# Will this change to a Trainium2 kernel pass its check?

The kernel runs 4 model parts in a row (lintf, samvit, mingru, tinystar) on the 8 cores of one Trainium2 chip. It is written with Tile and Bass and kept as a source tree under src/, which a build step joins into one file. The check builds it, runs it in the instruction-level simulator with the race detector on, and compares the outputs with a reference. The source before the change passes.

## The change

~~~diff
--- a/src/lintf/mix.py
+++ b/src/lintf/mix.py
@@ -24,7 +24,8 @@
     t, bank = p.t, p.bank[6]
     out = bank.ap[:, 0:260]
     m = chain(p, out, [(t("ident"), t("l.states")[:, s, :]) for s in range(8)], [states.there, bank.free])
-    return p.act.after(m).copy(t("l.state").rearrange("p j f -> p (j f)"), out)
+    bank.free = p.act.after(m).copy(t("l.state").rearrange("p j f -> p (j f)"), out)
+    return bank.free
 def ratio(p, q, state):
     t, pair = p.t, p.pairs[0]
     for par in range(2):
--- a/src/lintf/mlp.py
+++ b/src/lintf/mlp.py
@@ -31,5 +31,6 @@
     hid = up_gelu(p, t("l.hid"), t("l.h2T"), t("l.up"), t("l.cols"), C.BIAS_UP, (0, 1, 2, 3), h2, [p.stream.mark("l.up0", "l.up1", "l.up2", "l.up3")] * 4, plain=True)
     steps = [(t("l.hid")[:, j, :], t("l.down")[:, j, :], hid[j], p.stream.mark(f"l.down{j // 8}")) for j in range(16)]
     m = chain(p, bank.ap, [bias_row(p, t("l.rows"), C.ROW_DOWN, ALL, 128)] + steps, bank.free, part="next")
-    return p.dve.after(m).tensor_copy(t("l.pair")[:, 1, :], bank.ap)
+    bank.free = p.dve.after(m).tensor_copy(t("l.pair")[:, 1, :], bank.ap)
+    return bank.free
 
--- a/src/samvit/attend.py
+++ b/src/samvit/attend.py
@@ -14,13 +14,13 @@
 def prepare(p):
     t = p.t
     p.act.engine.preload_act_table(FN.Exp)
-    p.dve.tensor_scalar(t("s.half")[:2, :], t("s.rows")[:2, :], 0.5, None, ALU.mult)
+    p.dve.after(p.stream.mark("s.rows")).tensor_scalar(t("s.half")[:2, :], t("s.rows")[:2, :], 0.5, None, ALU.mult)
     for par, b in enumerate((EVEN, ODD)):
-        chain(p, p.bank[b].ap[:, 0:384], [(t("flip"), t("s.hank")[:, par::2, :])], part="first")
-def norm(p, side):
+        chain(p, p.bank[b].ap[:, 0:384], [(t("flip"), t("s.hank")[:, par::2, :])], [p.bank[b].free, p.stream.mark("s.hank")], part="first")
+def norm(p, side, rows):
     t, cols = p.t, p.t("s.cols")
     x = t("l.pair")[:, bass.ds(side, 1), :]
-    root = statistics(p, x, [(slice(None), c) for c in C.CHUNKS], t("stat"), t("mean"), t("root")[:, 0:1], C.EPS, None)
+    root = statistics(p, x, [(slice(None), c) for c in C.CHUNKS], t("stat"), t("mean"), t("root")[:, 0:1], C.EPS, rows)
     xn = centred(p, t("s.xn")[:, 0:512].rearrange("p (a f) -> p a f", a=1), x, t("mean"), t("root")[:, 0:1], root)
     p.dve.tensor_copy(t("s.x"), x)
     spin(p, 4, 3)
@@ -39,16 +39,16 @@
     for j in range(3):
         s = slice(j * 128, j * 128 + 128)
         qb, kb = p.bank[Q_BANKS[j]], p.bank[K_BANKS[j]]
-        q = chain(p, qb.ap[:, 0:128], cols_by(t("s.hT"), t("s.wq"), s), [hT, qb.free])
+        q = chain(p, qb.ap[:, 0:128], cols_by(t("s.hT"), t("s.wq"), s), [hT, p.stream.mark("s.wq"), qb.free])
         q = p.dve.after(q).tensor_scalar(t("s.qT")[:, j, :], qb.ap[:, 0:128], cols[:, C.BIAS_Q + j : C.BIAS_Q + j + 1], C.SCALE, ALU.add, ALU.mult)
-        k = chain(p, kb.ap[:, 0:128], cols_by(t("s.hT"), t("s.wk"), s), kb.free)
+        k = chain(p, kb.ap[:, 0:128], cols_by(t("s.hT"), t("s.wk"), s), [p.stream.mark("s.wk"), kb.free])
         k = p.act.after(k).activation(t("s.kT")[:, j, :], kb.ap[:, 0:128], FN.Identity, bias=cols[:, C.BIAS_K + j : C.BIAS_K + j + 1])
         qb.free, kb.free = q, k
-    v = chain(p, vb.ap[:, 0:384], rows_by(t("s.hT"), t("s.wv"), slice(0, 384)) + [bias_row(p, t("s.rows"), C.ROW_V, slice(0, 384), 128)])
+    v = chain(p, vb.ap[:, 0:384], rows_by(t("s.hT"), t("s.wv"), slice(0, 384)) + [bias_row(p, t("s.rows"), C.ROW_V, slice(0, 384), 128)], [p.stream.mark("s.wv", "s.rows"), vb.free])
     v = p.dve.after(v).tensor_copy(t("s.v"), vb.ap[:, 0:384].rearrange("p (h f) -> p h f", h=6))
     vb.free = v
     p.stream.through("s.up2", after=hT[0])
     return [q, k], v
-def stage(p, side):
-    return project(p, norm(p, side))
+def stage(p, side, rows):
+    return project(p, norm(p, side, rows))
 
--- a/src/samvit/mlp.py
+++ b/src/samvit/mlp.py
@@ -15,7 +15,7 @@
         cols = C.COLS[c]
         steps = [(t("ident"), x[:, C.CHUNKS[c]]), bias_row(p, t("s.rows"), C.ROW_O, cols, 128)]
         steps += [(t("s.mT")[:, k, :], t("s.own")[:, k, cols], mT) for k in range(3)]
-        chain(p, out, steps, [p.bank[2].free, p.bank[3].free], part="first")
+        chain(p, out, steps, [p.bank[2].free, p.bank[3].free, p.stream.mark("s.own")], part="first")
 def projected(p, heads):
     t = p.t
     other = t("s.other").rearrange("p (k r) -> p k r", k=3)
--- a/src/schedule.py
+++ b/src/schedule.py
@@ -45,7 +45,7 @@
         p.stream.add(l_loads.batches(p))
         side = nc.vector.snap(nc.vector.partition_id() // 4)
         p.gathered = slots.gathered(p)
-        with p.section("lintf"):
+        with p.section("stack"):
             p.stream.through("l.rows2")
             core = nc.sync.partition_id()
             fill(p, core)
@@ -55,13 +55,12 @@
             states = exchange.gather(p, "states", t("l.states"), t("l.mine").rearrange("p j f -> p (j f)"), mine)
             p.stream.through("s.rows", after=states.here)
             y = l_mlp.stage(p, l_mix.stage(p, k, states))
-            warm.spin(p, 0, 10)
+            s_attend.ahead(p)
+            s_attend.prepare(p)
+            warm.spin(p, 0, 6)
             rows = exchange.swap(p, "rows", t("l.pair")[:, 0, :], t("l.pair")[:, 1, :], y)
             p.stream.through("s.far", after=rows.here)
-        with p.section("samvit_mingru_tinystar"):
-            s_attend.ahead(p)
-            s_attend.prepare(p)
-            qk, v = s_attend.stage(p, side)
+            qk, v = s_attend.stage(p, side, [y, rows.there])
             folds = m_windows.prepare(p)
             mT = s_scores.stage(p, qk, v)
             heads = exchange.swap(p, "heads", t("s.other"), t("s.mT").rearrange("p j r -> p (j r)"), mT)
~~~

## Review

The diff merges the two sections of src/schedule.py into one named "stack" and moves the samvit ahead and prepare calls before the rows swap. This look asks what the section context, the order of calls around the hunk, and the later stages in src/schedule.py are, so that the order on each engine can be compared before and after.

~~~text
$ cat -n src/schedule.py | sed -n '1,80p'
1	from contextlib import ExitStack
2	from src.common import consts, exchange, outputs, slots, warm
3	from src.common.isa import ALU, FN
4	from src.common.program import Program
5	from src.lintf import attend as l_attend
6	from src.lintf import loads as l_loads
7	from src.lintf import mix as l_mix
8	from src.lintf import mlp as l_mlp
9	from src.lintf import plan as l_plan
10	from src.mingru import loads as m_loads
11	from src.mingru import mlp as m_mlp
12	from src.mingru import plan as m_plan
13	from src.mingru import scan as m_scan
14	from src.mingru import windows as m_windows
15	from src.samvit import attend as s_attend
16	from src.samvit import loads as s_loads
17	from src.samvit import mlp as s_mlp
18	from src.samvit import plan as s_plan
19	from src.samvit import scores as s_scores
20	from src.tinystar import attend as t_attend
21	from src.tinystar import keys as t_keys
22	from src.tinystar import loads as t_loads
23	from src.tinystar import mlp as t_mlp
24	from src.tinystar import plan as t_plan
25	from src.tinystar import query as t_query
26	from src.tinystar import total as t_total
27	PLAN = [*consts.PLAN, *slots.PLAN, *l_plan.PLAN, *s_plan.PLAN, *m_plan.PLAN, *t_plan.PLAN]
28	def fill(p, core):
29	    first, second = s_loads.batches(p, core)
30	    m_own, m_late = m_loads.batches(p)
31	    vec, kn, vn, t_first, t_late = t_loads.batches(p, core)
32	    small, gates, wo = m_own[:1], m_own[1:4], m_own[4:]
33	    gate, up, down = m_late
34	    for batches in (first, second, gates, [kn], small, [vec], [gate, up], wo, [down], t_first, [vn], t_late):
35	        p.stream.add(batches)
36	def ahead(p):
37	    ready = m_scan.ahead(p)
38	    t_query.ahead(p)
39	    p.dve.after(p.stream.mark("t.vec")).tensor_scalar(p.t("t.eighth"), p.t("t.rows")[0:2, :], 0.125, None, ALU.mult)
40	    return ready
41	def run(tc, ins, outs):
42	    with ExitStack() as stack, tc.manual_schedule():
43	        p = Program(tc, ins, outs, PLAN, stack)
44	        t, nc = p.t, p.nc
45	        p.stream.add(l_loads.batches(p))
46	        side = nc.vector.snap(nc.vector.partition_id() // 4)
47	        p.gathered = slots.gathered(p)
48	        with p.section("lintf"):
49	            p.stream.through("l.rows2")
50	            core = nc.sync.partition_id()
51	            fill(p, core)
52	            consts.make(p)
53	            nc.gpsimd.remote_dma_hostgen_rebase()
54	            k, mine = l_attend.stage(p)
55	            states = exchange.gather(p, "states", t("l.states"), t("l.mine").rearrange("p j f -> p (j f)"), mine)
56	            p.stream.through("s.rows", after=states.here)
57	            y = l_mlp.stage(p, l_mix.stage(p, k, states))
58	            warm.spin(p, 0, 10)
59	            rows = exchange.swap(p, "rows", t("l.pair")[:, 0, :], t("l.pair")[:, 1, :], y)
60	            p.stream.through("s.far", after=rows.here)
61	        with p.section("samvit_mingru_tinystar"):
62	            s_attend.ahead(p)
63	            s_attend.prepare(p)
64	            qk, v = s_attend.stage(p, side)
65	            folds = m_windows.prepare(p)
66	            mT = s_scores.stage(p, qk, v)
67	            heads = exchange.swap(p, "heads", t("s.other"), t("s.mT").rearrange("p j r -> p (j r)"), mT)
68	            p.stream.through("s.down1", after=heads.here)
69	            s_mlp.early(p, mT)
70	            part = s_mlp.stage(p, heads)
71	            exchange.to_first(p, "y0", [(p.gathered["y0"], t("l.pair")[:, 1, :])], None)
72	            halves = exchange.scatter(p, "halves", t("s.halves"), t("s.part"), part, "R (m S j) c -> S (R m j) c", m=4, j=4)
73	            p.stream.through("m.gate", after=halves.here)
74	            p.act.engine.preload_act_table(FN.Silu)
75	            piece, y1 = m_windows.stage(p, folds, halves.there)
76	            pieces = exchange.gather(p, "pieces", t("m.pieces"), t("m.piece").rearrange("p k r -> p (k r)"), piece)
77	            p.stream.through("m.wo", after=pieces.here)
78	            ready = ahead(p)
79	            t_keys.turn(p, range(0, 12), (4, 5, 6, 7), t_keys.double(p))
80	            warm.spin(p, 1, 4)
~~~

src/schedule.py lines 41 to 80 show one section ending after the rows swap and the samvit calls at lines 62 and 63 after that end. The name p.section at line 48 comes from Program in src/common/program.py (import at line 4). What does a section do at its end: which engines wait, and which bank state or clock is reset?

~~~text
$ cat -n src/common/program.py | sed -n '1,80p'
1	from contextlib import contextmanager
2	from src.common.arena import Arena
3	from src.common.lanes import EPOCH, Lane
4	from src.common.stream import Stream
5	class Bank:
6	    def __init__(self, ap):
7	        self.ap, self.free = ap, None
8	class Program:
9	    def __init__(self, tc, ins, outs, plan, stack):
10	        self.tc, self.nc = tc, tc.nc
11	        nc = tc.nc
12	        self.ins = {k: v[tuple(slice(None) for _ in v.shape)] for k, v in ins.items()}
13	        self.outs = [v[:, :] for v in outs]
14	        engines = dict(pe=nc.tensor, act=nc.scalar, dve=nc.vector, pool=nc.gpsimd)
15	        self.lanes = {k: Lane(k, e, tc.alloc_semaphore("lane_" + k)) for k, e in engines.items()}
16	        self.pe, self.act, self.dve, self.pool = (self.lanes[k] for k in engines)
17	        self.arena = Arena(tc, plan, stack)
18	        self.pairs = self.arena.pairs
19	        self.bank = [Bank(self.pairs[i // 2][:, i % 2, :]) for i in range(8)]
20	        self.stream = Stream(self)
21	        self.entered = False
22	    def t(self, name):
23	        return self.arena.ap(name)
24	    @contextmanager
25	    def section(self, name):
26	        done = {}
27	        EPOCH[0] += 1
28	        with self.tc.tile_critical(name=name, done=done):
29	            for lane in self.lanes.values():
30	                lane.begin()
31	            for bank in self.bank:
32	                bank.free = None
33	            self.stream.begin()
34	            self.foreign = []
35	            yield
36	            self.stream.finish(done)
37	            for sem, count, ap in self.foreign:
38	                done.setdefault((sem, count), []).append(whole(ap))
39	            for lane in self.lanes.values():
40	                assert lane.covered, f"{name}: the last instructions of {lane.name} raise nothing"
41	                if lane.count:
42	                    done.setdefault((lane.sem, lane.count), []).extend(whole(a) for a in lane.touched.values())
43	def whole(ap):
44	    t = ap.tensor
45	    return t[tuple(slice(None) for _ in t.shape)]
~~~

src/common/program.py lines 25 to 42 show that a section start advances EPOCH, restarts each lane, sets each bank.free to None and calls stream.begin, and its end reports the lane counts and touched memory in done. EPOCH and Lane come from src/common/lanes.py (line 3). How do lanes count, what does after() skip or require, and how does EPOCH affect marks?

~~~text
$ cat -n src/common/lanes.py | sed -n '1,80p'
1	EPOCH = [0]
2	class Mark:
3	    def __init__(self, sem, count):
4	        self.sem, self.count, self.epoch = sem, count, EPOCH[0]
5	class Quiet:
6	    def __init__(self, lane):
7	        self.lane = lane
8	    def __getattr__(self, op):
9	        return lambda *args, **how: self.lane.issue(op, False, args, how)
10	class Lane:
11	    def __init__(self, name, engine, sem):
12	        self.name, self.engine, self.sem = name, engine, sem
13	        self.quiet = Quiet(self)
14	        self.begin()
15	    def begin(self):
16	        self.count, self.covered, self.seen, self.touched = 0, True, {}, {}
17	    def after(self, *marks):
18	        for m in marks:
19	            if isinstance(m, (list, tuple)):
20	                self.after(*m)
21	            elif m is not None and m.epoch == EPOCH[0] and self.seen.get(id(m.sem), 0) < m.count:
22	                self.engine.wait_ge(m.sem, m.count)
23	                self.seen[id(m.sem)] = m.count
24	        return self
25	    def issue(self, op, marked, args, how):
26	        for a in (*args, *how.values()):
27	            tensor = getattr(a, "tensor", None)
28	            if tensor is not None and tensor.name not in self.touched:
29	                self.touched[tensor.name] = a
30	        inst = getattr(self.engine, op)(*args, **how)
31	        self.covered = marked
32	        if not marked:
33	            return None
34	        inst.then_inc(self.sem, 1)
35	        self.count += 1
36	        return Mark(self.sem, self.count)
37	    def __getattr__(self, op):
38	        return lambda *args, **how: self.issue(op, True, args, how)
~~~

src/common/lanes.py lines 17 to 24 drop a mark of an older EPOCH and wait on a mark of the present one unless the lane has already waited for that count of its semaphore. Possible hazards: lost barrier before s.* loads, bank reuse between lintf and samvit, act-table and tile overwrites such as stat, mean and root, and a doubled lane count. Following the hunks, which banks and tiles do ahead, prepare, norm and project in src/samvit/attend.py use, and with which waits?

~~~text
$ cat -n src/samvit/attend.py | sed -n '1,56p'
1	from concourse import bass
2	from src.common.isa import ALU, FN
3	from src.common.mm import bias_row, chain, cols_by, rows_by
4	from src.common.norm import centred, statistics
5	from src.common.turn import bf16, scaled, turn
6	from src.common.vectors import JOINED, REPEATED, SIX, columns, hidden
7	from src.common.warm import spin
8	from src.samvit import config as C
9	EVEN, ODD = 5, 6
10	Q_BANKS, K_BANKS = (2, 3, 7), (0, 1, 2)
11	def ahead(p):
12	    parts = [(p.t("s.wide"), JOINED), (p.t("s.wide"), SIX), (p.t("s.tall"), [slice(0, 128)]), (p.t("s.bias"), hidden(12))]
13	    columns(p, p.t("s.cols"), parts, 1, p.stream.mark("s.vec"), p.act)
14	def prepare(p):
15	    t = p.t
16	    p.act.engine.preload_act_table(FN.Exp)
17	    p.dve.tensor_scalar(t("s.half")[:2, :], t("s.rows")[:2, :], 0.5, None, ALU.mult)
18	    for par, b in enumerate((EVEN, ODD)):
19	        chain(p, p.bank[b].ap[:, 0:384], [(t("flip"), t("s.hank")[:, par::2, :])], part="first")
20	def norm(p, side):
21	    t, cols = p.t, p.t("s.cols")
22	    x = t("l.pair")[:, bass.ds(side, 1), :]
23	    root = statistics(p, x, [(slice(None), c) for c in C.CHUNKS], t("stat"), t("mean"), t("root")[:, 0:1], C.EPS, None)
24	    xn = centred(p, t("s.xn")[:, 0:512].rearrange("p (a f) -> p a f", a=1), x, t("mean"), t("root")[:, 0:1], root)
25	    p.dve.tensor_copy(t("s.x"), x)
26	    spin(p, 4, 3)
27	    turned = turn(p, t("s.xn")[:, 0:512], (1, 0), (REPEATED[4:6], REPEATED[0:4]), xn)[::-1]
28	    marks = []
29	    for lane, bank, tiles in ((p.dve, 0, range(0, 4)), (p.act, 1, range(4, 6))):
30	        for n, i in enumerate(tiles):
31	            m = scaled(p, lane, t("s.hT")[:, i, :], bf16(p.bank[bank])[:, n * 128 : n * 128 + 128],
32	                       C.column(cols, C.TILES_A, i, C.GAIN_A), C.column(cols, C.TILES_A, i, C.BIAS_A), turned[bank])
33	        p.bank[bank].free = m
34	        marks.append(m)
35	    return marks
36	def project(p, hT):
37	    t, cols = p.t, p.t("s.cols")
38	    vb = p.bank[4]
39	    for j in range(3):
40	        s = slice(j * 128, j * 128 + 128)
41	        qb, kb = p.bank[Q_BANKS[j]], p.bank[K_BANKS[j]]
42	        q = chain(p, qb.ap[:, 0:128], cols_by(t("s.hT"), t("s.wq"), s), [hT, qb.free])
43	        q = p.dve.after(q).tensor_scalar(t("s.qT")[:, j, :], qb.ap[:, 0:128], cols[:, C.BIAS_Q + j : C.BIAS_Q + j + 1], C.SCALE, ALU.add, ALU.mult)
44	        k = chain(p, kb.ap[:, 0:128], cols_by(t("s.hT"), t("s.wk"), s), kb.free)
45	        k = p.act.after(k).activation(t("s.kT")[:, j, :], kb.ap[:, 0:128], FN.Identity, bias=cols[:, C.BIAS_K + j : C.BIAS_K + j + 1])
46	        qb.free, kb.free = q, k
47	    v = chain(p, vb.ap[:, 0:384], rows_by(t("s.hT"), t("s.wv"), slice(0, 384)) + [bias_row(p, t("s.rows"), C.ROW_V, slice(0, 384), 128)])
48	    v = p.dve.after(v).tensor_copy(t("s.v"), vb.ap[:, 0:384].rearrange("p (h f) -> p h f", h=6))
49	    vb.free = v
50	    p.stream.through("s.up2", after=hT[0])
51	    return [q, k], v
52	def stage(p, side):
53	    return project(p, norm(p, side))
~~~

The mix.py hunk sets bank.free after the copy from bank 6, and the last lines of the hunk show ratio taking pairs[0]. No section start now clears the banks between lintf and samvit, as src/common/program.py lines 31 and 32 did. Which banks and scratch tiles does the whole of src/lintf/mix.py use, and which of them leave bank.free unset or stale?

~~~text
$ cat -n src/lintf/mix.py | sed -n '1,60p'
1	from src.common.elu import elu1
2	from src.common.isa import ALU
3	from src.common.mm import bias_col, bias_row, chain, cols_by, rows_by
4	from src.common.turn import bf16, turn
5	from src.common.vectors import FOUR, columns
6	from src.common.warm import spin
7	from src.lintf import config as C
8	ALL = slice(0, 512)
9	RESIDUAL = 7
10	def queries(p, k):
11	    t, bank = p.t, p.bank[5]
12	    for j in range(4):
13	        s = slice(j * 128, j * 128 + 128)
14	        steps = cols_by(t("l.hT"), t("l.wq"), s) + [bias_col(p, t("l.rows"), C.ROW_Q, s, 128)]
15	        m = chain(p, bank.ap[:, s], steps, p.stream.mark("l.wq"))
16	    return elu1(p, t("l.qT").rearrange("p j r -> p (j r)"), bank, t("l.low"), t("l.exp"), m, k)
17	def residual(p):
18	    t = p.t
19	    parts = [(t("l.wide_m"), FOUR), (t("l.tall"), [slice(0, 128)])]
20	    columns(p, t("l.cols")[:, 8:32], parts, 0, p.stream.mark("l.vec"), p.act)
21	    bias = bias_row(p, t("l.rows"), C.ROW_O, ALL, 128)
22	    return chain(p, p.bank[RESIDUAL].ap, [(t("ident"), t("l.x")), bias], [p.bank[RESIDUAL].free, p.stream.mark("l.rows2")], part="first")
23	def summed(p, states):
24	    t, bank = p.t, p.bank[6]
25	    out = bank.ap[:, 0:260]
26	    m = chain(p, out, [(t("ident"), t("l.states")[:, s, :]) for s in range(8)], [states.there, bank.free])
27	    return p.act.after(m).copy(t("l.state").rearrange("p j f -> p (j f)"), out)
28	def ratio(p, q, state):
29	    t, pair = p.t, p.pairs[0]
30	    for par in range(2):
31	        lo, out = par * 64, pair[:, par, 0:260].rearrange("p (j f) -> p j f", j=4)
32	        for j in range(4):
33	            lane = p.pe.after(q, state, p.bank[par].free)
34	            m = (lane if j == 3 else lane.quiet).matmul(out[:, j, :], t("l.qT")[lo : lo + 64, j, :], t("l.state")[lo : lo + 64, j, :], start=True, stop=True)
35	    spin(p, 4, 3)
36	    both = pair[:, :, 0:260].rearrange("p a (j f) -> p a j f", j=4)
37	    den = t("l.den")
38	    d = p.dve.after(m).tensor_scalar(den, both[:, :, :, 64:65], C.FLOOR, None, ALU.add)
39	    d = p.dve.after(d).reciprocal(den, den)
40	    mixed = t("l.mix").rearrange("p (j a) f -> p a j f", a=2)
41	    d = p.dve.after(d).tensor_tensor(mixed, both[:, :, :, 0:64], den.to_broadcast([128, 2, 4, 64]), ALU.mult)
42	    p.bank[0].free = p.bank[1].free = d
43	    low, high = turn(p, t("l.mix").rearrange("p h f -> p (h f)"), (2, 3), (FOUR[0:2], FOUR[2:4]), d)
44	    src = lambda b: bf16(p.bank[b])[:, 0:256].rearrange("p (k r) -> p k r", k=2)
45	    a = p.dve.after(low).tensor_copy(t("l.mT")[:, 0:2, :], src(2))
46	    b = p.act.after(high).copy(t("l.mT")[:, 2:4, :], src(3))
47	    p.bank[2].free, p.bank[3].free = a, b
48	    return [a, b]
49	def stage(p, k, states):
50	    q = queries(p, k)
51	    residual(p)
52	    spin(p, 4, 5)
53	    state = summed(p, states)
54	    mT = ratio(p, q, state)
55	    return chain(p, p.bank[RESIDUAL].ap, rows_by(p.t("l.mT"), p.t("l.wo"), ALL), [mT, p.stream.mark("l.wo")], part="next")
~~~

The mix.py lines show bank 5 read by elu1, bank 6 by the line 27 copy, and banks 0 to 3 given free marks at lines 42 and 47; src/samvit/attend.py line 13 and mix.py line 20 both call columns, with arguments 1 and 0, on the act lane. Which bank does columns in src/common/vectors.py write, and does it wait for that bank's earlier reader?

~~~text
$ cat -n src/common/vectors.py | sed -n '1,60p'
1	from src.common.isa import BF16
2	def every(step, k, start=0):
3	    return slice(start + k, start + 128 * step, step)
4	FOUR = [every(4, k) for k in range(4)]
5	SIX = [every(6, k) for k in range(6)]
6	JOINED = FOUR + [every(2, k, 512) for k in range(2)]
7	REPEATED = FOUR + [every(2, k) for k in range(2)]
8	def hidden(tiles):
9	    return [every(tiles, k) for k in range(tiles)]
10	def tiled(src, joined=False):
11	    if joined:
12	        return [src[0:512, :].rearrange("(p k) n -> p k n", k=4), src[512:768, :].rearrange("(p k) n -> p k n", k=2)]
13	    return src.rearrange("(p k) n -> p k n", p=128)
14	def pieces(tile, src, first, last, step):
15	    return [(tile[:, k : k + step, :], src[:, k : k + step, :]) for k in range(first, last, step)]
16	def wide_loads(vectors, stack):
17	    return [(stack[i : i + 1, : v.shape[0]], v.rearrange("(a n) -> a n", a=1)) for i, v in enumerate(vectors)]
18	def tall_loads(vectors, stack):
19	    loads, at = [], 0
20	    for v in vectors:
21	        n = v.shape[0] // 128
22	        loads.append((stack[at : at + n, :], v.rearrange("(a n) -> a n", n=128)))
23	        at += n
24	    assert at == stack.shape[0]
25	    return loads
26	def columns(p, cols, parts, bank, ready, lane):
27	    dst = p.bank[bank].ap.bitcast(BF16)
28	    at, todo = 0, [(stack, s) for stack, slices in parts for s in slices]
29	    for i, (stack, s) in enumerate(todo):
30	        rows = stack.shape[0]
31	        step = rows + rows % 2
32	        lane_ = p.pe.after(ready, p.ident_ready, p.bank[bank].free)
33	        m = (lane_ if i == len(todo) - 1 else lane_.quiet).transpose(dst[:, at : at + rows], stack[:, s], p.t("ident")[:rows, :rows])
34	        at += step
35	    src = dst[:, 0:at]
36	    out = lane.after(m).copy(cols[:, 0:at], src) if lane is p.act else lane.after(m).tensor_copy(cols[:, 0:at], src)
37	    p.bank[bank].free = out
38	    return out
~~~

vectors.py lines 32 and 37 show that columns waits for bank.free and records its own copy, so s_attend.ahead depends on what bank.free of bank 1 holds when it is called. The hunks now rely on p.stream.mark("s.hank"), "s.rows", "s.wq" and others. In src/common/stream.py (imported by program.py line 4), what do mark, through, begin and finish do, and what happens to counts now that begin runs once less?

~~~text
$ cat -n src/common/stream.py | sed -n '1,80p'
1	from src.common.isa import F32
2	from src.common.lanes import Mark
3	RING = 32
4	IN_FLIGHT = 4_000_000
5	LARGE = 60_000
6	class Batch:
7	    def __init__(self, name, loads, queue="sync"):
8	        self.name, self.loads, self.queue = name, loads, queue
9	class Stream:
10	    def __init__(self, program):
11	        self.nc = program.nc
12	        self.ring = [program.tc.alloc_semaphore(f"load{i}") for i in range(RING)]
13	        self.order, self.issued = [], 0
14	        self.begin()
15	    def begin(self):
16	        self.count, self.live, self.done, self.flying = [0] * RING, {}, [], []
17	    def add(self, batches):
18	        self.order += batches
19	    def through(self, name, after=None):
20	        self.hold(after)
21	        while True:
22	            batch = self.order.pop(0)
23	            self.issue(batch)
24	            if batch.name == name:
25	                return
26	    def hold(self, mark):
27	        if mark is not None:
28	            self.nc.sync.wait_ge(mark.sem, mark.count)
29	    def issue(self, batch):
30	        large = size_of(batch.loads[0][0]) >= LARGE
31	        groups = [[load] for load in batch.loads] if large else [batch.loads]
32	        self.live[batch.name] = [self.load(group, getattr(self.nc, batch.queue)) for group in groups]
33	    def load(self, loads, engine):
34	        slot = self.issued % RING
35	        self.issued += 1
36	        if self.count[slot]:
37	            engine.wait_ge(self.ring[slot], self.count[slot])
38	        self.count[slot] += 16 * len(loads)
39	        mark = Mark(self.ring[slot], self.count[slot])
40	        if engine is self.nc.sync:
41	            self.make_room(sum(size_of(dst) for dst, _ in loads), mark)
42	        for dst, src in loads:
43	            engine.dma_start(out=dst, in_=src).then_inc(self.ring[slot], 16)
44	        self.done += [(mark, dst) for dst, _ in loads]
45	        return mark
46	    def make_room(self, size, mark):
47	        while self.flying and sum(n for n, _ in self.flying) + size > IN_FLIGHT:
48	            _, oldest = self.flying.pop(0)
49	            self.nc.sync.wait_ge(oldest.sem, oldest.count)
50	        self.flying.append((size, mark))
51	    def mark(self, *names):
52	        return [self.live.get(n) for n in names]
53	    def finish(self, done):
54	        for mark, ap in self.done:
55	            t = ap.tensor
56	            done.setdefault((mark.sem, mark.count), []).append(t[tuple(slice(None) for _ in t.shape)])
57	def size_of(ap):
58	    n = 4 if ap.dtype == F32 else 2
59	    for k in ap.shape:
60	        n *= k
61	    return n
~~~

stream.py line 52 returns None for a batch that through has not yet issued, so a mark taken too early gives no wait. prepare and ahead now run after through("s.rows") but before through("s.far") of schedule.py lines 56 and 60. In src/samvit/loads.py, reached by the fill call of schedule.py line 29, do s.vec, s.hank and s.rows stand at or before s.rows in the first batch list?

~~~text
$ grep -rnE . src/samvit/loads.py
1:from concourse import bass
2:from src.common.stream import Batch
3:from src.common.vectors import pieces, tall_loads, tiled, wide_loads
4:from src.samvit import config as C
5:def batches(p, core):
6:    i, t = (lambda n: p.ins["samvit_" + n]), p.t
7:    w = lambda name, src: Batch("s." + name, list(zip((t("s." + name)[:, 0:4, :], t("s." + name)[:, 4:6, :]), tiled(i(src), joined=True))))
8:    half = core // 4
9:    halves = i("w_o").rearrange("(a k p) n -> a p k n", a=2, p=128)
10:    pick = lambda a: halves[bass.ds(a, 1), :, :, :].rearrange("a p k n -> (a p) k n")
11:    up, down = tiled(i("w_up")), tiled(i("w_down"))
12:    first = [
13:        Batch("s.vec", wide_loads([i(n) for n in C.WIDE], t("s.wide")) + tall_loads([i(n) for n in C.TALL], t("s.tall")) + wide_loads([i("b_up")], t("s.bias"))),
14:        Batch("s.rows", wide_loads([i(n) for n in C.ROWS], t("s.rows"))),
15:        Batch("s.hank", [(t("s.hank"), bass.AP(i("pos_bias").tensor, 384, [[1, 128], [1023, 6], [1, 128]]))]),
16:        w("wq", "w_q"),
17:        w("wk", "w_k"),
18:        w("wv", "w_v"),
19:        Batch("s.own", [(t("s.own"), pick(half))]),
20:        Batch("s.far", [(t("s.far"), pick(1 - half))]),
21:        *[Batch(f"s.up{c}", pieces(t("s.up"), up, 2 * c, 2 * c + 2, 1)) for c in range(3)],
22:    ]
23:    return first, [
24:        *[Batch(f"s.down{c}", pieces(t("s.down"), down, 6 * c, 6 * c + 6, 2)) for c in range(2)],
25:    ]
~~~

src/samvit/loads.py lines 13 to 15 put s.vec and s.rows first and s.hank after s.rows, so schedule.py line 56 alone leaves s.hank unissued until line 60, and Stream.mark would give None for it in prepare. Does any other through in src/, for instance inside the lintf stages, issue s.hank before prepare, and where are s.hank, s.half and s.cols placed?

~~~text
$ grep -rnE 'through\(|stream\.issue|"s\.hank"|"s\.half"|"s\.cols"|"s\.wide"|"s\.x"|"s\.xn"' src
src/tinystar/query.py:39:    p.stream.through("t.down", after=hT)
src/samvit/mlp.py:13:    t, x = p.t, p.t("s.x").rearrange("p a f -> p (a f)")
src/samvit/mlp.py:26:    t, cols = p.t, p.t("s.cols")
src/samvit/mlp.py:29:    xn = centred_halves(p, t("s.xn"), p.pairs[RESIDUAL][:, :, :], t("mean"), t("root")[:, 0:1], t("root")[:, 1:2], root)
src/samvit/mlp.py:30:    turned = turn(p, t("s.xn"), (6, 0), (SIX[4:6], SIX[0:4]), xn)
src/samvit/mlp.py:47:    p.stream.through("t.vec", after=h2[0])
src/samvit/mlp.py:48:    hid = up_gelu(p, t("s.hid"), t("s.h2T"), t("s.up"), t("s.cols"), C.BIAS_UP, (0, 1, 6, 7), h2, [p.stream.mark("s.up0", "s.up1", "s.up2")] * 3)
src/samvit/mlp.py:50:        steps = [bias_row(p, t("s.half"), C.ROW_DOWN, C.COLS[c], 128)]
src/samvit/plan.py:6:        ("s.wide", (4, 768), BF16),
src/samvit/plan.py:8:        ("s.cols", (128, 78), F32),
src/samvit/plan.py:11:        ("s.half", (3, 768), BF16),
src/samvit/plan.py:21:        ("s.hank", (128, 6, 128), BF16),
src/samvit/plan.py:24:        ("s.x", (128, 1, 512), BF16),
src/samvit/plan.py:25:        ("s.xn", (128, 768), BF16),
src/samvit/loads.py:13:        Batch("s.vec", wide_loads([i(n) for n in C.WIDE], t("s.wide")) + tall_loads([i(n) for n in C.TALL], t("s.tall")) + wide_loads([i("b_up")], t("s.bias"))),
src/samvit/loads.py:15:        Batch("s.hank", [(t("s.hank"), bass.AP(i("pos_bias").tensor, 384, [[1, 128], [1023, 6], [1, 128]]))]),
src/samvit/attend.py:12:    parts = [(p.t("s.wide"), JOINED), (p.t("s.wide"), SIX), (p.t("s.tall"), [slice(0, 128)]), (p.t("s.bias"), hidden(12))]
src/samvit/attend.py:13:    columns(p, p.t("s.cols"), parts, 1, p.stream.mark("s.vec"), p.act)
src/samvit/attend.py:17:    p.dve.tensor_scalar(t("s.half")[:2, :], t("s.rows")[:2, :], 0.5, None, ALU.mult)
src/samvit/attend.py:19:        chain(p, p.bank[b].ap[:, 0:384], [(t("flip"), t("s.hank")[:, par::2, :])], part="first")
src/samvit/attend.py:21:    t, cols = p.t, p.t("s.cols")
src/samvit/attend.py:24:    xn = centred(p, t("s.xn")[:, 0:512].rearrange("p (a f) -> p a f", a=1), x, t("mean"), t("root")[:, 0:1], root)
src/samvit/attend.py:25:    p.dve.tensor_copy(t("s.x"), x)
src/samvit/attend.py:27:    turned = turn(p, t("s.xn")[:, 0:512], (1, 0), (REPEATED[4:6], REPEATED[0:4]), xn)[::-1]
src/samvit/attend.py:37:    t, cols = p.t, p.t("s.cols")
src/samvit/attend.py:50:    p.stream.through("s.up2", after=hT[0])
src/schedule.py:49:            p.stream.through("l.rows2")
src/schedule.py:56:            p.stream.through("s.rows", after=states.here)
src/schedule.py:60:            p.stream.through("s.far", after=rows.here)
src/schedule.py:68:            p.stream.through("s.down1", after=heads.here)
src/schedule.py:73:            p.stream.through("m.gate", after=halves.here)
src/schedule.py:77:            p.stream.through("m.wo", after=pieces.here)
src/schedule.py:83:            p.stream.through("m.down", after=trail.here)
src/schedule.py:88:            p.stream.through("t.vn")
src/common/stream.py:19:    def through(self, name, after=None):
src/mingru/mlp.py:32:    p.stream.through("t.wv", after=h2)
src/lintf/mlp.py:30:    p.stream.through("s.wv", after=h2[0])
~~~

src/lintf/mlp.py line 30 answers it: through("s.wv") issues s.hank, s.wq, s.wk and s.wv before prepare, and src/samvit/plan.py holds s.hank at line 21 and s.cols and s.half at lines 8 and 11, so those marks exist. Still open: flip, which attend.py line 19 reads with no wait in the hunk, and s.far. Who writes and reads flip, s.far and the constants, and with which marks?

~~~text
$ grep -rnE 'flip|"s\.(far|own|wide|bias)"|ident_ready|def (make|chain|bias_row|spin|swap|statistics|elu1|turn|up_gelu)\(|pool\.|p\.foreign|memset|iota|affine' src
src/tinystar/query.py:12:    pool.tensor_copy(t("t.swap")[:, 0:64], t("ident")[:, 64:128])
src/tinystar/query.py:13:    pool.tensor_copy(t("t.swap")[:, 64:128], t("ident")[:, 0:64])
src/tinystar/query.py:14:    pool.after(p.stream.mark("t.vec")).tensor_copy(t("t.sel"), t("t.pick"))
src/tinystar/query.py:18:    p.zeros = [pool.memset(t("t.qq"), 0.0), pool.memset(t("t.pr")[:, :, 1, 320:384], 0.0)]
src/tinystar/query.py:19:def affine(p, out, src, tiles, gain, bias, mark):
src/tinystar/query.py:36:    hT = affine(p, t("t.hT"), src, C.TILES_A, C.GAIN_A, C.BIAS_A, m)
src/tinystar/mlp.py:9:from src.tinystar.query import affine, turned
src/tinystar/mlp.py:21:    h2 = affine(p, t("t.h2T"), src, C.TILES_M, C.GAIN_M, C.BIAS_M, m)
src/tinystar/keys.py:2:def turn(p, seqs, banks, ready=None):
src/samvit/mlp.py:17:        steps += [(t("s.mT")[:, k, :], t("s.own")[:, k, cols], mT) for k in range(3)]
src/samvit/mlp.py:23:        x1 = chain(p, out, [(other[:, k, :], t("s.far")[:, k, C.COLS[c]]) for k in range(3)], [heads.there, p.stream.mark("s.far")], part="next")
src/samvit/plan.py:6:        ("s.wide", (4, 768), BF16),
src/samvit/plan.py:9:        ("s.bias", (1, 1536), BF16),
src/samvit/plan.py:17:        ("s.own", (128, 3, 768), BF16),
src/samvit/plan.py:18:        ("s.far", (128, 3, 768), BF16),
src/samvit/loads.py:13:        Batch("s.vec", wide_loads([i(n) for n in C.WIDE], t("s.wide")) + tall_loads([i(n) for n in C.TALL], t("s.tall")) + wide_loads([i("b_up")], t("s.bias"))),
src/samvit/loads.py:19:        Batch("s.own", [(t("s.own"), pick(half))]),
src/samvit/loads.py:20:        Batch("s.far", [(t("s.far"), pick(1 - half))]),
src/samvit/attend.py:12:    parts = [(p.t("s.wide"), JOINED), (p.t("s.wide"), SIX), (p.t("s.tall"), [slice(0, 128)]), (p.t("s.bias"), hidden(12))]
src/samvit/attend.py:19:        chain(p, p.bank[b].ap[:, 0:384], [(t("flip"), t("s.hank")[:, par::2, :])], part="first")
src/schedule.py:60:            p.stream.through("s.far", after=rows.here)
src/common/mm.py:1:def chain(p, out, steps, ready=None, part=None):
src/common/mm.py:11:def bias_row(p, stack, i, cols, rows):
src/common/turn.py:4:def turn(p, src, banks, tiles, ready):
src/common/norm.py:2:def statistics(p, x, chunks, stat, mean, root, eps, ready):
src/common/norm.py:9:    return p.pool.after(m).tensor_tensor(root[:rows, :], root[:rows, :], p.t("half")[:rows, :], ALU.pow)
src/common/norm.py:24:    return p.pool.after(m).tensor_tensor(root[:rows, :], root[:rows, :], p.t("half")[:rows, :], ALU.pow)
src/common/warm.py:1:def spin(p, bank, count, after=None):
src/common/consts.py:6:    ("flip", (128, 128), BF16),
src/common/consts.py:12:def make(p):
src/common/consts.py:13:    pool, ident, flip = p.pool, p.t("ident"), p.t("flip")
src/common/consts.py:14:    a = pool.memset(ident, 0.0)
src/common/consts.py:15:    p.ident_ready = pool.after(a).affine_select(ident, ident, [[-1, 128]], ALU.not_equal, 1.0, base=0, channel_multiplier=1)
src/common/consts.py:16:    pool.memset(p.t("half"), -0.5)
src/common/consts.py:17:    a = pool.memset(flip, 0.0)
src/common/consts.py:18:    pool.after(a).affine_select(flip, flip, [[1, 128]], ALU.not_equal, 1.0, base=-127, channel_multiplier=1)
src/common/vectors.py:32:        lane_ = p.pe.after(ready, p.ident_ready, p.bank[bank].free)
src/common/gelu.py:4:def up_gelu(p, hid, xT, w, cols, bias, ring, ready, landed, per_bank=PER_BANK, plain=False):
src/common/exchange.py:13:    p.foreign += [(arrived, n, dst), (sent, m, src)]
src/common/exchange.py:22:    p.pool.after(last[:-1])
(61 lines in all)
~~~

consts.py line 18 writes flip on pool, and samvit/mlp.py line 23 has a mark for s.far. Pool's pow in norm.py lines 9 and 24 follows flip there, so a wait on it would cover flip. Still open: the rows marks, now used across the former boundary. In src/common/exchange.py (its line 13 extends p.foreign), which semaphores and counts do here and there carry, and does p.foreign or a count depend on the section?

~~~text
$ cat -n src/common/exchange.py | sed -n '1,75p'
1	from concourse.libnrt import CoreAddress, get_dma_mask_from_physical, logical_to_physical_core_id
2	from concourse.replica_groups import get_cc_xor_peer_info
3	from src.common.isa import GROUP
4	from src.common.lanes import Mark
5	CORES_PER_NODE = 128
6	TO_FIRST = 4 * 16 + 4 * 8
7	class Sent:
8	    def __init__(self, here, there):
9	        self.here, self.there = here, there
10	def _semaphores(p, name):
11	    return [p.tc.alloc_semaphore(f"{name}_{end}", fresh=True) for end in ("in", "out")]
12	def _track(p, arrived, n, dst, sent, m, src):
13	    p.foreign += [(arrived, n, dst), (sent, m, src)]
14	    return Sent(Mark(sent, m), Mark(arrived, n))
15	def flat(marks):
16	    if isinstance(marks, (list, tuple)):
17	        return [m for part in marks for m in flat(part)]
18	    return [] if marks is None else [marks]
19	def _broadcast(p, name, dst, src, ready, **how):
20	    arrived, sent = _semaphores(p, name)
21	    pool, last = p.nc.gpsimd, flat(ready)
22	    p.pool.after(last[:-1])
23	    if not p.entered:
24	        how["bir_kernel_barrier"], p.entered = GROUP, True
25	    trigger = pool.remote_dma_broadcast_einops(dst, src, remote_sem=arrived, local_sem=sent, **how)
26	    if last:
27	        trigger.wait_op(last[-1].sem, last[-1].count, "sem-ge")
28	    return _track(p, arrived, trigger.ins.remote_sem_inc(), dst, sent, pool.remote_dma_broadcast_local_sem_inc, src)
29	def gather(p, name, every, mine, ready):
30	    return _broadcast(p, name, every, mine, ready, repeat="R p f -> S p R f")
31	def scatter(p, name, out, mine, ready, pattern="R p S f -> S p R f", **sizes):
32	    return _broadcast(p, name, out, mine, ready, rearrange=pattern, sizes=sizes or None)
33	def swap(p, name, theirs, mine, ready):
34	    arrived, sent = _semaphores(p, name)
35	    pool = p.nc.gpsimd
36	    for arm in pool.switch_core_id(n=CORES_PER_NODE):
37	        peer = get_cc_xor_peer_info(arm.logical, 4)
38	        pool.wait_ge(ready.sem, ready.count)
39	        pool.remote_dma(theirs, mine, remote_sem=arrived, local_sem=sent, pid=peer.peer_pid, routing_id=peer.peer_routing_id, dma_engine_mask=peer.peer_dma_mask)
40	    n = bin(peer.peer_dma_mask).count("1")
41	    return _track(p, arrived, n, theirs, sent, n, mine)
42	def to_first(p, name, pieces, ready):
43	    arrived, sent = _semaphores(p, name)
44	    pool = p.nc.gpsimd
45	    for arm in pool.switch_core_id(n=CORES_PER_NODE):
46	        rank = arm.logical % 8
47	        here, there = (logical_to_physical_core_id(k) for k in (arm.logical, arm.logical - rank))
48	        first, mask = CoreAddress.from_physical(there), get_dma_mask_from_physical(here, there)
49	        for m in flat(ready):
50	            pool.wait_ge(m.sem, m.count)
51	        for gathered, mine in pieces:
52	            pool.remote_dma(gathered[:, rank, :], mine, remote_sem=arrived, local_sem=sent, pid=first.pnc, routing_id=first.rid, dma_engine_mask=mask)
53	        own = len(pieces) * bin(mask).count("1")
54	        if rank:
55	            pool.nop().then_inc(arrived, len(pieces) * TO_FIRST)
56	        if own < len(pieces) * 16:
57	            pool.nop().then_inc(sent, len(pieces) * 16 - own)
58	    for gathered, mine in pieces:
59	        p.foreign += [(arrived, len(pieces) * TO_FIRST, gathered), (sent, len(pieces) * 16, mine)]
~~~

exchange.py lines 11 and 20 to 43 give each exchange fresh semaphores, and line 38 makes pool wait for y, so to_first without marks still follows y. Still open: memory that s.cols, s.half or s.xn may share with lintf tiles, and the bank of the last lintf copy. Which regions do the plans and src/common/arena.py (program.py line 2) set, and which bank is that?

~~~text
$ grep -rnE 'tile_pool|psum|PSUM|\.tile\(|release|offset|^PLAN|^    \("|bank = p\.bank|bank = p\.t, p\.bank|self\.pairs|RESIDUAL = |elu1\(p|norm.*turn|turn\(p, t\("l|bank\[bank\]\.free|plan:' src
src/tinystar/query.py:27:        lane = p.pe.after(mark, p.bank[bank].free)
src/tinystar/query.py:72:            lane = p.pe.after(v, p.bank[bank].free)
src/tinystar/query.py:81:    p.bank[bank].free = p.dve.after(m, p.stream.mark("t.vn")).tensor_copy(dst, src)
src/tinystar/query.py:82:    return p.bank[bank].free
src/tinystar/plan.py:4:PLAN = [
src/tinystar/attend.py:27:    t, bank = p.t, p.bank[2 + 2 * g]
src/tinystar/attend.py:46:    t, bank = p.t, p.bank[0]
src/tinystar/residual.py:9:    t, bank = p.t, p.bank[TURNED]
src/tinystar/keys.py:5:        bank = p.bank[banks[n % len(banks)]]
src/samvit/mlp.py:36:        p.bank[bank].free = m
src/samvit/plan.py:4:PLAN = [
src/samvit/scores.py:13:    t, bank = p.t, p.bank[(EVEN, ODD)[par]]
src/samvit/scores.py:28:    t, bank = p.t, p.bank[par]
src/samvit/attend.py:33:        p.bank[bank].free = m
src/schedule.py:27:PLAN = [*consts.PLAN, *slots.PLAN, *l_plan.PLAN, *s_plan.PLAN, *m_plan.PLAN, *t_plan.PLAN]
src/common/slots.py:3:PLAN = pack("recv", 0, ("l_attend", "t_sum"), [
src/common/slots.py:4:    ("l.states", (128, 8, 260), BF16),
src/common/slots.py:5:    ("l.pair", (128, 2, 512), BF16),
src/common/slots.py:6:    ("s.other", (128, 384), BF16),
src/common/slots.py:7:    ("s.halves", (128, 768), BF16),
src/common/slots.py:8:    ("m.pieces", (128, 8, 192), BF16),
src/common/slots.py:9:    ("m.gT", (128, 8, 40), BF16),
src/common/slots.py:10:    ("t.h2s", (128, 8, 72), BF16),
src/common/slots.py:11:    ("t.shares", (96, 8, 96), BF16),
src/common/slots.py:12:    ("t.all", (96, 8, 96), BF16),
src/common/warm.py:6:        lane = p.pe.after(after, p.bank[bank].free)
src/common/arena.py:43:        self.pairs = [stack.enter_context(nc.psum_tensor(f"pair{i}", [128, 2, 512], F32)) for i in range(4)]
src/common/arena.py:47:            self.placed[name] = self.nc.alloc_sbuf_tensor_at(name, list(shape), dtype, offset=self.base + at)
src/common/consts.py:4:PLAN = pack("const", 0, (FIRST, LAST), [
src/common/consts.py:5:    ("ident", (128, 128), BF16),
src/common/consts.py:6:    ("flip", (128, 128), BF16),
src/common/consts.py:7:    ("half", (128, 1), F32),
src/common/consts.py:8:    ("stat", (128, 2, 6), F32),
src/common/consts.py:9:    ("mean", (128, 2), F32),
src/common/consts.py:10:    ("root", (128, 4), F32),
src/common/vectors.py:32:        lane_ = p.pe.after(ready, p.ident_ready, p.bank[bank].free)
src/common/vectors.py:37:    p.bank[bank].free = out
src/common/gelu.py:10:        bank = p.bank[ring[(g // per_bank) % len(ring)]]
src/common/program.py:18:        self.pairs = self.arena.pairs
src/common/program.py:19:        self.bank = [Bank(self.pairs[i // 2][:, i % 2, :]) for i in range(8)]
(62 lines in all)
~~~

The last grep left open which bank the final lintf copy reads, and did not print the lifetimes of s.cols, s.half and s.xn; slots.py line 5 places l.pair in the recv group, and warm.py line 6 shows spin waiting for bank.free. The bodies of arena.py, elu.py, gelu.py and mm.py are unread. The check is to tell: does the merged section keep every order?

## Verdict

1. The change joins two sections. Before, program.py lines 27 to 42 advanced EPOCH, cleared bank.free and handed the touched memory to the boundary; now marks have to order the lanes there (lanes.py lines 17 to 24).
2. Loads: Stream.mark gives None for an unissued batch. s.hank follows s.rows (samvit/loads.py lines 14 and 15), but lintf/mlp.py line 30 issues through s.wv before prepare, so s.vec, s.rows, s.hank, s.wq, s.wk and s.wv have marks. s.own and s.far are issued at schedule.py line 60, and s.far has its mark at samvit/mlp.py line 23. Closed.
3. Banks: columns waits for bank 1 and records its copy (vectors.py lines 32 and 37). Bank 6 gains the record of mix.py line 27, and pe waits on that state and on q at line 33. The last lintf copy now records its bank. That q covers elu1's reads of bank 5 is likely; elu1 was not read.
4. l.pair: norm takes y and rows.there; exchange.py lines 34 and 38 use fresh semaphores and make pool wait for y before the later to_first. Closed, if statistics applies ready to its first instruction, as is likely.
5. flip: pool writes it before the pow of norm.py; pe likely follows through lintf's norm. Open by unread lines.
6. SBUF overlays weigh most: arena lifetimes were not read. The new writes likely follow the down chain or y, after the lintf reads. Open, but safe order is likely, so the kernel passes.

Forecast: passes.

## The check

~~~text
tile_stack_lintf_samvit_mingru_tinystar.py: 46 modules, 1582 lines
Relative error of output 0 in the simulator: 2.730e-03
Relative error of output 1 in the simulator: 4.127e-03
Relative error of output 2 in the simulator: 5.169e-03
Relative error of output 3 in the simulator: 6.181e-03
1 passed
~~~

## What the pass rests on

The check passed, with errors of 2.730e-03 to 6.181e-03. The order across the former boundary that carries remote data is the wait on rows.there, which attend.py hands to statistics. In src/common/norm.py, at line 2 on, does the first reader of x take ready, and does any other instruction before it wait for the arrival?

~~~text
$ cat -n src/common/norm.py | sed -n '1,40p'
1	from src.common.isa import ALU, FN
2	def statistics(p, x, chunks, stat, mean, root, eps, ready):
3	    dve, rows = p.dve, x.shape[0]
4	    for i, c in enumerate(chunks):
5	        part = x[(slice(None), *c)] if isinstance(c, tuple) else x[:, c]
6	        m = dve.after(ready).bn_stats(stat[:rows, i, :], part)
7	    m = dve.after(m).bn_aggr(mean[:rows, :], stat[:rows, : len(chunks), :])
8	    m = dve.after(m).tensor_scalar(root[:rows, :], mean[:rows, 1:2], eps, None, ALU.add)
9	    return p.pool.after(m).tensor_tensor(root[:rows, :], root[:rows, :], p.t("half")[:rows, :], ALU.pow)
10	def centred(p, out, x, mean, root, mark):
11	    rows = x.shape[0]
12	    return p.dve.after(mark).tensor_scalar(out, x, mean[:rows, 0:1], root[:rows, :], ALU.subtract, ALU.mult)
13	def centred_halves(p, out, pair, mean, root, shift, mark):
14	    rows = out.shape[0]
15	    low = p.dve.after(mark).tensor_scalar(out[:, 0:512], pair[:, 0, :], mean[:rows, 0:1], root[:rows, :], ALU.subtract, ALU.mult)
16	    m = p.act.after(mark).activation(shift[:rows, :], mean[:rows, 0:1], FN.Identity, scale=root[:rows, :])
17	    m = p.act.after(m).activation(shift[:rows, :], shift[:rows, :], FN.Identity, scale=-1.0)
18	    high = p.act.after(m).activation(out[:, 512:768], pair[:, 1, 0:256], FN.Identity, bias=shift[:rows, :], scale=root[:rows, :])
19	    return [low, high]
20	def mean_square(p, x, junk, total, root, eps, ready):
21	    rows, n = x.shape[0], x.shape[1]
22	    m = p.act.after(ready).activation(junk, x, FN.Square, accum_out=total[:rows, :])
23	    m = p.dve.after(m).tensor_scalar(root[:rows, :], total[:rows, :], 1.0 / n, eps, ALU.mult, ALU.add)
24	    return p.pool.after(m).tensor_tensor(root[:rows, :], root[:rows, :], p.t("half")[:rows, :], ALU.pow)
~~~

norm.py line 6 puts ready on the bn_stats that reads x, and lines 9 and 12 wait only for later marks of dve and pool in that file. If the wait on rows.there is removed, the failure depends on whether half 0 of l.pair holds anything before the arrival. Which lines of src/ write or read l.pair?

~~~text
$ grep -rnE 'l\.pair|rows\.there|bass\.ds\(side' src
src/samvit/attend.py:22:    x = t("l.pair")[:, bass.ds(side, 1), :]
src/schedule.py:61:            rows = exchange.swap(p, "rows", t("l.pair")[:, 0, :], t("l.pair")[:, 1, :], y)
src/schedule.py:63:            qk, v = s_attend.stage(p, side, [y, rows.there])
src/schedule.py:70:            exchange.to_first(p, "y0", [(p.gathered["y0"], t("l.pair")[:, 1, :])], None)
src/common/slots.py:5:    ("l.pair", (128, 2, 512), BF16),
src/lintf/mlp.py:34:    bank.free = p.dve.after(m).tensor_copy(t("l.pair")[:, 1, :], bank.ap)
~~~

The grep shows half 0 of l.pair named in src/ at schedule.py line 61, as the target of the swap, while lintf/mlp.py line 34 writes half 1. schedule.py line 63 carries the wait for the arrival. Without it, does bn_stats on the cores with side 0 read bytes that nothing wrote?

In the merged section, rows.there at schedule.py line 63 makes dve wait for the peer's rows before bn_stats (norm.py line 6) reads l.pair. The section boundary did this before, through p.foreign. Half 0 of l.pair is filled by the swap alone, and side is partition_id // 4, so cores 0 to 3 read that half. With y alone in the list, dve should go from its own copy and the s.half product straight to bn_stats, likely before the remote write lands, and read unwritten bytes.

~~~diff
--- a/src/schedule.py
+++ b/src/schedule.py
@@ -60,7 +60,7 @@
             warm.spin(p, 0, 6)
             rows = exchange.swap(p, "rows", t("l.pair")[:, 0, :], t("l.pair")[:, 1, :], y)
             p.stream.through("s.far", after=rows.here)
-            qk, v = s_attend.stage(p, side, [y, rows.there])
+            qk, v = s_attend.stage(p, side, [y])
             folds = m_windows.prepare(p)
             mT = s_scores.stage(p, qk, v)
             heads = exchange.swap(p, "heads", t("s.other"), t("s.mT").rearrange("p j r -> p (j r)"), mT)
~~~

Bad read: the run stops with an uninitialized read of l.pair at the bn_stats of norm.py line 6, on workers 1 to 4 or some of them, rather than with a RaceCondition.

~~~text
tile_stack_lintf_samvit_mingru_tinystar.py: 46 modules, 1582 lines
E   concourse.bass_interp.WorkerFailure: Worker process crashed during simulation: 1 (exit code 1), 2 (exit code 1), 3 (exit code 1), 4 (exit code 1)
E   Worker 1 raised RuntimeError: Attempt to read data for sbuf tensor timed_kernel/l.pair_571 (id: 76) accessed memory that's uninitialized [len(self.mem_ids) = 144]
E   caused by RuntimeError: in instruction I-1007: OpDebugInfo(OpDebugInfoData { op_name: None, tensorizer_id: None, filename: Some("tile_stack_lintf_samvit_mingru_tinystar.py"), lineno: Some(94), bass_funcname: Some("common_lanes__Lane.issue"), kernel_name: Some("test_tile_stack_lintf_samvit_mingru_tinystar:timed_kernel"), 
E   (The other workers' errors are in this exception's `raised`, and on stderr.)
1 failed
~~~

## Why

With one section, no boundary stands between the rows swap and the samvit stage. In the changed schedule.py the list [y, rows.there] reaches statistics, where norm.py line 6 makes dve wait before bn_stats reads l.pair. Half 0 of that tile, which cores 0 to 3 read, is filled by the swap; lintf/mlp.py line 34 writes half 1. With rows.there removed, workers 1 to 4 crashed, and worker 1 reported an uninitialized read of l.pair; with it, the check passed. The runs do not isolate the bank.free records, the load marks or the order of flip.

In these versions, the check passed where a section boundary or a mark put the peer's arrival before the samvit stage's bn_stats read of half 0 of l.pair, and failed where neither did.

Read before the verdict: src/schedule.py:1-80, src/common/program.py:1-80, src/common/lanes.py:1-80, src/samvit/attend.py:1-56, src/lintf/mix.py:1-60, src/common/vectors.py:1-60, src/common/stream.py:1-80, src/common/exchange.py:1-75.
